# Will this change to a Trainium2 kernel pass its check?

The kernel runs 3 model parts in a row (gemma1b, dsv2, olmo1) on the 8 cores of one Trainium2 chip. It is written with Tile and Bass and kept as a source tree under src/, which a build step joins into one file. The check builds it, runs it in the instruction-level simulator with the race detector on, and compares the outputs with a reference. The source before the change passes.

## The change

~~~diff
--- a/src/common/ffn.py
+++ b/src/common/ffn.py
@@ -1,5 +1,5 @@
 from src.common.consts import ALU
-def lift(nc, s, banks, tiles, depth, gate, up, moving, act_fn, act, hidden, columns, split=0):
+def lift(nc, s, banks, tiles, depth, gate, up, moving, act_fn, act, hidden, columns, split=0, root=None):
     pe, sc, dve = s.pe, s.act, s.dve
     ring, counts, fulls = 3 if split else len(banks), [], {}
     def products(bank, at, w, m, ks):
@@ -22,15 +22,31 @@
                 nc.tensor.wait_ge(dve.sem, counts[i - ring])
             products(bank, 0, gate, m, range(depth))
             fulls[i] = pe.up(products(bank, 256, up, m, range(depth)))
-        nc.scalar.wait_ge(pe.sem, fulls[i])
-        if i >= ring:
-            nc.scalar.wait_ge(dve.sem, counts[i - ring])
-        lit = sc.up(nc.scalar.activation(act(i % ring)[:rows, :columns], bank[:rows, :columns], act_fn))
+        into, got = act(i % ring)[:rows, :columns], bank[:rows, :columns]
+        if root is not None:
+            nc.vector.wait_ge(pe.sem, fulls[i])
+            if i >= ring:
+                nc.vector.wait_ge(dve.sem, counts[i - ring])
+            nc.scalar.wait_ge(dve.sem, dve.up(times_root(nc, into, got, root)))
+        else:
+            nc.scalar.wait_ge(pe.sem, fulls[i])
+            if i >= ring:
+                nc.scalar.wait_ge(dve.sem, counts[i - ring])
+        lit = sc.up(nc.scalar.activation(into, got if root is None else into, act_fn))
         nc.vector.wait_ge(sc.sem, lit)
         counts.append(dve.up(nc.vector.tensor_tensor(hidden(m), act(i % ring)[:rows, :columns], second[:rows, at : at + columns], ALU.mult)))
         if i + ring >= len(tiles) and (not split or len(tiles) <= ring):
             s.free(dve, counts[-1], bank, *[second] * bool(wide))
     return counts
+def times_root(nc, out, gates, root):
+    rows, cores = out.shape[0], root.shape[1]
+    root = root[:rows]
+    if len(out.shape) == 2:
+        split = lambda ap: ap.rearrange("p (c t) -> p c t", c=cores)
+    else:
+        split = lambda ap: ap.rearrange("p i (c t) -> p i c t", c=cores)
+        root = root.unsqueeze(1).to_broadcast([rows, out.shape[1], *root.shape[1:]])
+    return nc.vector.tensor_tensor(split(out), split(gates), root, ALU.mult)
 def lift_waiting(nc, s, tiles, depth, gate, up, moving, place, columns):
     for i in tiles:
         bank, at = place(i)
@@ -38,17 +54,26 @@
             for k in range(depth):
                 last = nc.tensor.matmul(bank[: w(i, k).shape[-1], first : first + columns], w(i, k), moving(k), start=k == 0, stop=k == depth - 1)
     return s.pe.up(last)
-def leave_waiting(nc, s, groups, columns, act_fn, act, hidden):
-    ring, counts = act.shape[1], []
+def leave_waiting(nc, s, groups, columns, act_fn, act, hidden, root):
+    ring, dve, lit, counts = act.shape[1], s.dve, [], []
+    def views(j):
+        bank, tiles, rows = groups[j]
+        got = bank[:rows, : 2 * columns * len(tiles)].rearrange("p (i w c) -> p i w c", i=len(tiles), w=2)
+        return act[:rows, j % ring, : columns * len(tiles)].rearrange("p (i c) -> p i c", i=len(tiles)), got
+    def ready(j):
+        into, got = views(j)
+        if j >= ring:
+            nc.vector.wait_ge(dve.sem, counts[j - ring])
+        nc.scalar.wait_ge(dve.sem, dve.up(times_root(nc, into, got[:, :, 0, :], root)))
+        lit.append(s.act.up(nc.scalar.activation(into, into, act_fn)))
+    ready(0)
     for j, (bank, tiles, rows) in enumerate(groups):
-        n = len(tiles)
-        got = bank[:rows, : 2 * columns * n].rearrange("p (i w c) -> p i w c", i=n, w=2)
-        lit = act[:rows, j % ring, : columns * n].rearrange("p (i c) -> p i c", i=n)
-        if j >= ring:
-            nc.scalar.wait_ge(s.dve.sem, counts[j - ring])
-        nc.vector.wait_ge(s.act.sem, s.act.up(nc.scalar.activation(lit, got[:, :, 0, :], act_fn)))
-        counts.append(s.dve.up(nc.vector.tensor_tensor(hidden(tiles)[:rows], lit, got[:, :, 1, :], ALU.mult)))
-        s.free(s.dve, counts[-1], bank)
+        if j + 1 < len(groups):
+            ready(j + 1)
+        into, got = views(j)
+        nc.vector.wait_ge(s.act.sem, lit[j])
+        counts.append(dve.up(nc.vector.tensor_tensor(hidden(tiles)[:rows], into, got[:, :, 1, :], ALU.mult)))
+        s.free(dve, counts[-1], bank)
 def lower(nc, s, banks, outs, depth, down, hidden, ready, out, columns, view, halves=None, between=None, beside=None, sent=()):
     pe, sc, dve = s.pe, s.act, s.dve
     ring, freed, last_of = len(banks), [], {}
--- a/src/gemma1b/attn_out.py
+++ b/src/gemma1b/attn_out.py
@@ -1,12 +1,14 @@
-from src.common.consts import ALU, GELU, gain
+from src.common.consts import ALU, EPS, GELU, gain
 from src.common import norms
 from src.gemma1b.config import FIRST, HEADS, OWN, SPLIT, TILES, TURN
 def run(env, m):
     nc, lanes, c, b = env.nc, env.lanes, env.c, env.banks
-    uses = [m.ysums0, m.ysums1, c.ident, m.sq, m.xg, m.rs, m.rs2, m.t, m.xt, m.x1, m.x1b, m.h2, m.h2c, c.ones, c.gain, c.eps, *b[4:8]]
+    uses = [m.ysums0, m.ysums1, c.ident, m.sq, m.xg, m.rs, m.root, m.eps2, m.t, m.xt, m.xtg, m.ygg, m.gg, m.x1, m.x1b, m.h2, m.h2c, c.ones, c.gain, c.eps, *b[4:8]]
     with lanes.section("gemma.attn_out", uses) as s:
         s.warm()
         pe, act, dve = s.pe, s.act, s.dve
+        both = dve.up(nc.vector.tensor_tensor(m.gg[:], gain(c, "gemma1b_g_a2"), gain(c, "gemma1b_g_m"), ALU.mult))
+        xtg = dve.up(nc.vector.tensor_tensor(m.xtg[:], m.xt[:], norms.over_tokens(gain(c, "gemma1b_g_m"), OWN), ALU.mult))
         place = b[6][:, : OWN * TILES].rearrange("p (s n t) -> p s n t", s=2, n=TILES)
         for a, z, sums in ((0, SPLIT, m.ysums0), (SPLIT, TILES, m.ysums1)):
             for i in range(2):
@@ -20,28 +22,31 @@
         nc.tensor.wait_ge(act.sem, sq)
         total = pe.up(norms.total(nc, c.ones, b[7][:, :OWN], lambda k: m.sq[:, k, :], TILES))
         nc.vector.wait_ge(act.sem, sq)
-        gains = gain(c, "gemma1b_g_a2").unsqueeze(2).unsqueeze(3).to_broadcast([128, TILES, 2, TURN])
-        yg = dve.up(nc.vector.tensor_tensor(halves(m.xg[:]), y, gains, ALU.mult))
+        nc.vector.wait_ge(dve.sem, xtg)
+        for out, gains in ((m.ygg, m.gg[:]), (m.xg, gain(c, "gemma1b_g_a2"))):
+            yg = dve.up(nc.vector.tensor_tensor(halves(out[:]), y, gains.unsqueeze(2).unsqueeze(3).to_broadcast([128, TILES, 2, TURN]), ALU.mult))
         root = norms.root(nc, s, m.rs[:], b[7][:, :OWN], c.eps[:, 0:1], (pe, total))
         nc.vector.wait_ge(act.sem, root)
         nc.vector.wait_ge(dve.sem, yg)
-        groups, roots, gained = (slice(0, FIRST), slice(FIRST, OWN)), [], []
-        for g, out in zip(groups, (m.x1, m.x1b)):
-            n = g.stop - g.start
-            t = dve.up(nc.vector.tensor_tensor(m.t[:, :, g], m.xg[:, :, g], norms.over_tiles(m.rs[:, g], TILES), ALU.mult))
-            nc.vector.wait_ge(dve.sem, t)
+        groups = slice(0, FIRST), slice(FIRST, OWN)
+        times = lambda ap, g: nc.vector.tensor_tensor(m.t[:, :, g], ap[:, :, g], norms.over_tiles(m.rs[:, g], TILES), ALU.mult)
+        for g, out in zip(groups, (m.h2, m.h2c)):
+            nc.vector.wait_ge(dve.sem, dve.up(times(m.ygg, g)))
+            sent = dve.up(nc.vector.tensor_tensor(out[:], m.xtg[:, :, g], m.t[:, :, g], ALU.add))
+            s.free(dve, sent, out)
+        for g, out, bank in zip(groups, (m.x1, m.x1b), (b[5], b[4])):
+            nc.vector.wait_ge(dve.sem, sent)
+            nc.vector.wait_ge(dve.sem, dve.up(times(m.xg, g)))
             x1 = dve.up(nc.vector.tensor_tensor(out[:], m.xt[:, :, g], m.t[:, :, g], ALU.add))
             nc.scalar.wait_ge(dve.sem, x1)
             sq = act.up(norms.squares(nc, m.sq[:, :, g], out[:]))
-            nc.vector.wait_ge(dve.sem, x1)
-            gained.append(dve.up(nc.vector.tensor_tensor(m.xg[:, :, g], out[:], norms.over_tokens(gain(c, "gemma1b_g_m"), n), ALU.mult)))
             nc.tensor.wait_ge(act.sem, sq)
-            total = pe.up(norms.total(nc, c.ones, b[5][:, g] if g.start == 0 else b[4][:, g], lambda k: m.sq[:, k, g], TILES))
-            roots.append(norms.root(nc, s, m.rs2[:, g], b[5][:, g] if g.start == 0 else b[4][:, g], c.eps[:, 0:1], (pe, total)))
+            total = pe.up(norms.total(nc, c.ones, bank[:, g], lambda k: m.sq[:, k, g], TILES))
+            root = norms.root(nc, s, m.root[:, g], bank[:, g], c.eps[:, 0:1], (pe, total))
+        s.free(act, root, m.root)
         nc.scalar.preload_act_table_set(GELU)
-        for i, out in enumerate((m.h2, m.h2c)):
-            nc.vector.wait_ge(act.sem, roots[i])
-            nc.vector.wait_ge(dve.sem, gained[i])
-            s.free(dve, dve.up(nc.vector.tensor_tensor(out[:], m.xg[:, :, groups[i]], norms.over_tiles(m.rs2[:, groups[i]], TILES), ALU.mult)), out)
-        s.tick(dve)
+        nc.vector.wait_ge(act.sem, root)
+        for g, bank in zip(groups, (b[5], b[4])):
+            dve.up(nc.vector.tensor_scalar(m.eps2[:, g], bank[:, g], EPS[0], EPS[0], ALU.add, ALU.mult))
+        s.tick(act)
 
--- a/src/gemma1b/ffn.py
+++ b/src/gemma1b/ffn.py
@@ -10,10 +10,10 @@
 def _weights(m):
     gate = lambda i, k: m.gate[:, k, AT[i] : AT[i] + ROWS[i]]
     return gate, lambda i, k: m.up0[:, k, AT[i] : AT[i] + ROWS[i]] if k < LATE else m.up1[:, k - LATE, AT[i] : AT[i] + ROWS[i]]
-def _lift(nc, s, m, banks, tiles, hid, moving, columns):
+def _lift(nc, s, m, banks, tiles, hid, moving, columns, root):
     return ffn.lift(
         nc, s, banks, tiles, TILES, *_weights(m), moving,
-        ACT.Gelu_apprx_tanh, lambda i: m.act[:, i, :], lambda i: hid[: ROWS[i], i, :], columns,
+        ACT.Gelu_apprx_tanh, lambda i: m.act[:, i, :], lambda i: hid[: ROWS[i], i, :], columns, root=root,
     )
 def _down(m):
     return lambda n, k: m.down0[: ROWS[k], k, 128 * n : 128 * n + 128] if n < SPLIT else m.down1[: ROWS[k], k, 128 * (n - SPLIT) : 128 * (n - SPLIT) + 128]
@@ -25,11 +25,11 @@
     )
 def first(env, m, more, late):
     nc, b = env.nc, env.banks
-    uses = [m.hall, m.gate, m.up0, m.up1, m.down0, m.down1, m.act, m.hida, m.parta0, m.parta1, *b[:7]]
+    uses = [m.hall, m.roots, m.gate, m.up0, m.up1, m.down0, m.down1, m.act, m.hida, m.parta0, m.parta1, *b[:7]]
     uses += {id(t): t for t in more}.values()
     with env.lanes.section("gemma.ffn", uses) as s:
         s.warm()
-        ready = _lift(nc, s, m, b[0:3], TILES_ROWS, m.hida, lambda k: m.hall[:, :, k, :], 8 * FIRST)
+        ready = _lift(nc, s, m, b[0:3], TILES_ROWS, m.hida, lambda k: m.hall[:, :, k, :], 8 * FIRST, m.roots[:, :, :FIRST])
         out = ffn.in_halves(SPLIT, m.parta0, m.parta1)
         _lower(nc, s, m, b[3:7], range(TILES), m.hida, out, ready, 8 * FIRST, (SPLIT, m.parta0, m.parta1), lambda i: late(s, i))
 def lift_waiting(env, m, *tiles):
@@ -39,8 +39,8 @@
         ffn.lift_waiting(env.nc, s, tiles, TILES, *_weights(m), lambda k: m.hallc[:, :, k, :], place.get, MORE)
 def leave_waiting(env, m):
     groups = [(env.banks[b], tiles, ROWS[tiles[-1]]) for b, tiles in WAIT.items()]
-    with env.lanes.section("gemma.leave", [m.act, m.hidb, *(bank for bank, _, _ in groups)]) as s:
-        ffn.leave_waiting(env.nc, s, groups, MORE, ACT.Gelu_apprx_tanh, m.act, lambda tiles: m.hidb[:, tiles[0] : tiles[-1] + 1, :])
+    with env.lanes.section("gemma.leave", [m.act, m.hidb, m.roots, *(bank for bank, _, _ in groups)]) as s:
+        ffn.leave_waiting(env.nc, s, groups, MORE, ACT.Gelu_apprx_tanh, m.act, lambda tiles: m.hidb[:, tiles[0] : tiles[-1] + 1, :], m.roots[:, :, FIRST:])
 def lower_waiting(env, m):
     banks = [env.banks[i] for i in LOWER_WAIT]
     work = lambda s: ffn.lower_waiting(env.nc, s, range(len(banks) * 4), len(ROWS), _down(m), lambda k: m.hidb[: ROWS[k], k, :], lambda n: (banks[n // 4], MORE * (n % 4)), MORE)
--- a/src/gemma1b/fold.py
+++ b/src/gemma1b/fold.py
@@ -22,10 +22,13 @@
     nc, c, bank = env.nc, env.c, env.banks[6 if second else 5]
     t, sq, yg = _view(m, second)
     x1 = m.x1b if second else m.x1
-    with env.lanes.section("gemma.folded", [m.fold, m.fsq, m.rs2, x1, out, c.ones, c.eps, bank]) as s:
+    eps2 = m.eps2[:, FIRST:] if second else m.eps2[:, :FIRST]
+    with env.lanes.section("gemma.folded", [m.fold, m.fsq, m.rs2, m.eps2, x1, out, c.ident, c.ones, bank]) as s:
         s.warm()
-        total = s.pe.up(norms.total(nc, c.ones, bank[:, :t], lambda k: sq[:, k, :], TILES))
-        root = norms.root(nc, s, m.rs2[:, :t], bank[:, :t], c.eps[:, 0:1], (s.pe, total))
+        nc.tensor.matmul(bank[:, :t], c.ident[:, :], eps2, start=True, stop=False)
+        for k in range(TILES):
+            last = nc.tensor.matmul(bank[:, :t], c.ones[:, :], sq[:, k, :], start=False, stop=k == TILES - 1)
+        root = norms.root(nc, s, m.rs2[:, :t], bank[:, :t], 0.0, (s.pe, s.pe.up(last)))
         nc.vector.wait_ge(s.act.sem, root)
         scaled = s.dve.up(nc.vector.tensor_tensor(yg, yg, norms.over_tiles(m.rs2[:, :t], TILES), ALU.mult))
         nc.vector.wait_ge(s.dve.sem, scaled)
--- a/src/gemma1b/plan.py
+++ b/src/gemma1b/plan.py
@@ -50,6 +50,12 @@
     "x1b": (CONST + 1920, [128, 9, 16], F32),
     "hall": (A + 32800, [128, 8, 9, 32], BF16),
     "hallc": (A + 37408, [128, 8, 9, 16], BF16),
+    "roots": (A + 13280, [128, 8, 48], F32),
+    "eps2": (A + 14816, [128, 48], BF16),
+    "root": (A + 14912, [128, 48], F32),
+    "xtg": (A + 20544, [128, 9, 48], F32),
+    "ygg": (A + 22272, [128, 9, 48], F32),
+    "gg": (A + 24000, [128, 9], F32),
     "act": (A, [128, 3, 256], F32),
     "hida": (A + 3072, [128, 7, 256], BF16),
     "hidb": (A + 52096, [128, 7, 128], BF16),
--- a/src/schedule.py
+++ b/src/schedule.py
@@ -58,7 +58,7 @@
     rows = g_entry.own_rows(env.ins, g, pid), g_entry.query_rows(env.ins, g, pid)
     stream.run(([rows[0]], setup.own_angles(env.ins, t, pid), [wv], [rows[1]], [wq], setup.query_angles(env.ins, env.c, t, pid)))
     setup.identity(nc, env.lanes, env.c, t)
-    with Round(tc, [g.kvall[:], g.ysums0[:], g.ysums1[:], g.hall[:], g.hallc[:]]) as r:
+    with Round(tc, [g.kvall[:], g.ysums0[:], g.ysums1[:], g.hall[:], g.hallc[:], g.roots[:]]) as r:
         g_entry.own(env, g, t)
         setup.fill_gains(nc, env.lanes, env.arena, env.c, t)
         setup.fill_own(nc, env.lanes, env.arena, env.c, t)
@@ -77,13 +77,14 @@
         g_mix.run(env, g)
         r.scatter(1, g.yhead0[:])
         r.scatter(2, g.yhead1[:])
-        stream.sent(env.lanes, arrived=[g.ysums0, g.ysums1])
+        stream.sent(env.lanes)
         stream.gate()
         stream.batch(lifts[2])
         g_attn_out.run(env, g)
         r.gather(3, g.h2[:])
+        stream.sent(env.lanes, [g.pause])
         r.gather(4, g.h2c[:])
-        stream.sent(env.lanes, arrived=[g.hall])
+        r.gather(5, g.root[:], "R p t -> S p R t")
         ffn.warm(env, env.banks[7], g.gate, 5)
         setup.fill_rest(nc, env.lanes, env.arena, env.c, t)
 def gemma_ffn(env, g, d):
~~~

## Review

The diff alters one Round and its stream.sent calls in src/schedule.py, drops the arrived lists, adds a third gather after attn_out, and passes the tile pause to a stream.sent. Which tiles stand as Round slots, in what order do sends, scatters and gathers run, and what follows gemma_attention in the schedule?

~~~text
$ cat -n src/schedule.py | sed -n '40,118p'
40	    d = env.arena.lay("dsv2", d_plan.TABLE)
41	    o = env.arena.lay("olmo", o_plan.TABLE)
42	    t = setup.place(nc, env.arena)
43	    with tc.manual_schedule():
44	        gemma_attention(env, g, d, t)
45	        gemma_ffn(env, g, d)
46	        dsv2_attention(env, d, g, o)
47	        dsv2_out(env, d, g, o)
48	        dsv2_ffn(env, d, g, o)
49	        tail(env, g, d, o, outs)
50	def gemma_attention(env, g, d, t):
51	    nc, tc, stream = env.nc, env.tc, env.stream
52	    wk0, wk1, wq, wv, wo = g_layer.attention_loads(env, g)
53	    nc.scalar.preload_act_table_set(LOG_EXP)
54	    pid = nc.sync.partition_id()
55	    norm, *gains = setup.first_gains(env.ins, t)
56	    for loads in ([norm], [wk0], [wk1], gains):
57	        stream.batch(*loads, queue=nc.scalar)
58	    rows = g_entry.own_rows(env.ins, g, pid), g_entry.query_rows(env.ins, g, pid)
59	    stream.run(([rows[0]], setup.own_angles(env.ins, t, pid), [wv], [rows[1]], [wq], setup.query_angles(env.ins, env.c, t, pid)))
60	    setup.identity(nc, env.lanes, env.c, t)
61	    with Round(tc, [g.kvall[:], g.ysums0[:], g.ysums1[:], g.hall[:], g.hallc[:]]) as r:
62	        g_entry.own(env, g, t)
63	        setup.fill_gains(nc, env.lanes, env.arena, env.c, t)
64	        setup.fill_own(nc, env.lanes, env.arena, env.c, t)
65	        g_keys.run(env, g, t)
66	        r.gather(0, g.kvo[:])
67	        stream.sent(env.lanes)
68	        stream.gate()
69	        lifts = g_layer.lift_loads(env, g)
70	        stream.run(([wo], [lifts[0]], [lifts[1]]))
71	        setup.fill_queries(nc, env.lanes, env.arena, env.c, t)
72	        setup.mask(nc, env.lanes, env.c, t)
73	        g_queries.run(env, g)
74	        g_entry.residual(env, g)
75	        g_scores.run(env, g)
76	        setup.load_rest(nc, env.ins, env.c, t)
77	        g_mix.run(env, g)
78	        r.scatter(1, g.yhead0[:])
79	        r.scatter(2, g.yhead1[:])
80	        stream.sent(env.lanes, arrived=[g.ysums0, g.ysums1])
81	        stream.gate()
82	        stream.batch(lifts[2])
83	        g_attn_out.run(env, g)
84	        r.gather(3, g.h2[:])
85	        r.gather(4, g.h2c[:])
86	        stream.sent(env.lanes, arrived=[g.hall])
87	        ffn.warm(env, env.banks[7], g.gate, 5)
88	        setup.fill_rest(nc, env.lanes, env.arena, env.c, t)
89	def gemma_ffn(env, g, d):
90	    stream = env.stream
91	    stream.gate()
92	    down0, down1 = g_layer.lower_loads(env, g)
93	    more = d_layer.attention_loads(env, d)
94	    stream.run((down0, down1, [more["w_q"]], [more["w_kv"]], [more["w_lift"]], more["w_o"]))
95	    d_ffn.prepare(env, d.gate0, d.gate1, d.up0)
96	    d_keys.prepare(env, d)
97	    tensors, queries = d_layer.fold(env, d)
98	    def late(s, i):
99	        if i == 3:
100	            env.nc.scalar.preload_act_table_set(LOG_EXP)
101	        elif i > 4:
102	            queries(s, [i - 5])
103	    g_ffn.first(env, g, tensors, late)
104	def dsv2_attention(env, d, g, o):
105	    nc, tc, stream = env.nc, env.tc, env.stream
106	    lifts = d_layer.lift_loads(env, d)
107	    with Round(tc, [g.sumsa0[:], g.sumsa1[:], d.yall[:], d.latall[:]]) as r:
108	        r.scatter(0, g.parta0[:])
109	        r.scatter(1, g.parta1[:])
110	        stream.sent(env.lanes)
111	        stream.gate()
112	        stream.batch(lifts[0])
113	        g_ffn.lift_waiting(env, g, 0, 1, 2)
114	        g_fold.start(env, g, 0)
115	        g_fold.start(env, g, 1)
116	        g_fold.finish(env, g, False, d.y0a)
117	        g_ffn.lift_waiting(env, g, 3)
118	        r.gather(2, d.y0a[:])
~~~

The diff places six new tiles in src/gemma1b/plan.py: roots, eps2, root, xtg, ygg and gg, all at offsets from A. What else lies at A + 13280 to A + 14912 and at A + 20544 to A + 24000, and where is pause placed?

~~~text
$ cat -n src/gemma1b/plan.py | sed -n '1,80p'
1	from src.common.arena import BF16, CONST, F32, WEIGHT as W, WORK as A
2	TABLE = {
3	    "wk0": (W, [128, 4, 256], BF16),
4	    "wk1": (W + 2048, [128, 5, 256], BF16),
5	    "wv": (W + 4608, [128, 9, 256], BF16),
6	    "wq": (W + 9216, [128, 9, 256], BF16),
7	    "wo": (W + 13824, [128, 2, 1152], BF16),
8	    "gate": (W + 22080, [128, 9, 864], BF16),
9	    "up0": (W + 37632, [128, 4, 864], BF16),
10	    "up1": (W + 44544, [128, 5, 864], BF16),
11	    "down0": (W + 53184, [128, 7, 640], BF16),
12	    "down1": (W + 62144, [128, 7, 512], BF16),
13	    "xo": (A, [128, 1152], BF16),
14	    "xt": (A + 2304, [128, 9, 48], F32),
15	    "sq": (A + 4032, [128, 9, 48], BF16),
16	    "xg": (A + 4896, [128, 9, 48], F32),
17	    "rs": (A + 49600, [128, 48], F32),
18	    "kprod": (A + 6624, [128, 4, 48], F32),
19	    "ksq": (A + 7392, [128, 2, 48], BF16),
20	    "krs": (A + 7584, [128, 48], F32),
21	    "kvo": (A + 7776, [128, 4, 48], BF16),
22	    "kvall": (A + 8160, [128, 8, 4, 48], BF16),
23	    "xgo": (A + 11232, [128, 9, 48], BF16),
24	    "xq": (W + 69312, [128, 2, 1152], BF16),
25	    "sqq": (W + 73920, [128, 9, 192], BF16),
26	    "xgq": (A + 20544, [128, 9, 192], BF16),
27	    "vt": (A + 47008, [128, 2, 384], BF16),
28	    "v": (A + 43168, [128, 3, 256], BF16),
29	    "qprod": (A + 15168, [128, 4, 192], F32),
30	    "qsq": (A + 18240, [128, 2, 192], BF16),
31	    "rq": (A + 19008, [128, 2], F32),
32	    "rs2": (A + 19072, [128, 48], F32),
33	    "pause": (W + 79744, [128, 1024], BF16),
34	    "qt": (A + 19776, [128, 2, 192], BF16),
35	    "sm": (A + 20544, [128, 2, 384], F32),
36	    "p": (A + 23616, [128, 2, 384], BF16),
37	    "qraw": (A + 25920, [128, 2, 192], F32),
38	    "kraw": (A + 27456, [128, 2, 48], F32),
39	    "pt": (A + 28224, [128, 3, 192], BF16),
40	    "st": (A + 29376, [128, 16], F32),
41	    "mix": (A + 29440, [128, 2, 192], BF16),
42	    "yhead0": (A + 15168, [128, 8, 5, 24], BF16),
43	    "yhead1": (A + 17088, [128, 8, 4, 24], BF16),
44	    "ysums0": (A + 49792, [128, 8, 5, 24], BF16),
45	    "ysums1": (A + 51712, [128, 8, 4, 24], BF16),
46	    "t": (A + 30208, [128, 9, 48], F32),
47	    "h2": (A + 31936, [128, 9, 32], BF16),
48	    "h2c": (A + 32512, [128, 9, 16], BF16),
49	    "x1": (A + 45280, [128, 9, 32], F32),
50	    "x1b": (CONST + 1920, [128, 9, 16], F32),
51	    "hall": (A + 32800, [128, 8, 9, 32], BF16),
52	    "hallc": (A + 37408, [128, 8, 9, 16], BF16),
53	    "act": (A, [128, 3, 256], F32),
54	    "hida": (A + 3072, [128, 7, 256], BF16),
55	    "hidb": (A + 52096, [128, 7, 128], BF16),
56	    "parta0": (A + 6912, [128, 8, 5, 32], BF16),
57	    "parta1": (A + 9472, [128, 8, 4, 32], BF16),
58	    "partb": (A, [128, 8, 9, 16], BF16),
59	    "sumsa0": (A + 20544, [128, 8, 5, 32], BF16),
60	    "sumsa1": (A + 23104, [128, 8, 4, 32], BF16),
61	    "sumsb": (A + 49792, [128, 8, 9, 16], BF16),
62	    "fold": (A + 11520, [128, 9, 32], F32),
63	    "fsq": (A + 12672, [128, 9, 32], BF16),
64	    "nat": (A + 20736, [128, 1152], BF16),
65	}
~~~

The plan shows roots at A+13280 with 1536 bytes, to A+14816, then eps2 and root; gemma's rows at those bytes end at 13248 (fsq) and begin again at 15168 (yhead0), and pause lies in W. The schedule shows g_ffn.first and g_fold running after this round. Where is leave_waiting called, and where are the tiles of other tables with A offsets from 10000 to 15999?

~~~text
$ grep -rnE '"[a-z_0-9]+": \((A|WORK|WORK_AT) \+ 1[0-5][0-9]{3},|"[a-z_0-9]+": \(A( \+ [0-9]{1,4})?,|leave_waiting\(|^class (Round|Stream|Lanes)|def sent|\.pause' src
src/olmo1/plan.py:10:    "mean": (A + 3264, [128, 6], F32),
src/olmo1/plan.py:11:    "cen": (A + 2496, [128, 16, 6], F32),
src/olmo1/plan.py:12:    "cg": (A + 2880, [128, 16, 6], F32),
src/olmo1/plan.py:16:    "hall": (A + 13280, [128, 8, 16, 6], BF16),
src/olmo1/plan.py:18:    "qk": (A + 14816, [128, 192], BF16),
src/olmo1/plan.py:19:    "turned": (A + 15200, [128, 192], F32),
src/olmo1/plan.py:20:    "qr": (A + 15968, [128, 192], BF16),
src/olmo1/plan.py:27:    "ps": (A + 11520, [128, 128], BF16),
src/olmo1/plan.py:28:    "pt": (A + 11776, [128, 2, 96], BF16),
src/olmo1/plan.py:35:    "rows": (A + 7424, [128, 1792], BF16),
src/gemma1b/plan.py:13:    "xo": (A, [128, 1152], BF16),
src/gemma1b/plan.py:14:    "xt": (A + 2304, [128, 9, 48], F32),
src/gemma1b/plan.py:15:    "sq": (A + 4032, [128, 9, 48], BF16),
src/gemma1b/plan.py:16:    "xg": (A + 4896, [128, 9, 48], F32),
src/gemma1b/plan.py:18:    "kprod": (A + 6624, [128, 4, 48], F32),
src/gemma1b/plan.py:19:    "ksq": (A + 7392, [128, 2, 48], BF16),
src/gemma1b/plan.py:20:    "krs": (A + 7584, [128, 48], F32),
src/gemma1b/plan.py:21:    "kvo": (A + 7776, [128, 4, 48], BF16),
src/gemma1b/plan.py:22:    "kvall": (A + 8160, [128, 8, 4, 48], BF16),
src/gemma1b/plan.py:23:    "xgo": (A + 11232, [128, 9, 48], BF16),
src/gemma1b/plan.py:29:    "qprod": (A + 15168, [128, 4, 192], F32),
src/gemma1b/plan.py:42:    "yhead0": (A + 15168, [128, 8, 5, 24], BF16),
src/gemma1b/plan.py:53:    "act": (A, [128, 3, 256], F32),
src/gemma1b/plan.py:54:    "hida": (A + 3072, [128, 7, 256], BF16),
src/gemma1b/plan.py:56:    "parta0": (A + 6912, [128, 8, 5, 32], BF16),
src/gemma1b/plan.py:57:    "parta1": (A + 9472, [128, 8, 4, 32], BF16),
src/gemma1b/plan.py:58:    "partb": (A, [128, 8, 9, 16], BF16),
src/gemma1b/plan.py:62:    "fold": (A + 11520, [128, 9, 32], F32),
src/gemma1b/plan.py:63:    "fsq": (A + 12672, [128, 9, 32], BF16),
src/gemma1b/ffn.py:40:def leave_waiting(env, m):
src/gemma1b/ffn.py:43:        ffn.leave_waiting(env.nc, s, groups, MORE, ACT.Gelu_apprx_tanh, m.act, lambda tiles: m.hidb[:, tiles[0] : tiles[-1] + 1, :])
src/schedule.py:127:        g_ffn.leave_waiting(env, g)
src/schedule.py:154:        stream.sent(env.lanes, [g.pause])
src/common/stream.py:1:class Stream:
src/common/stream.py:7:    def sent(self, lanes, pause=(), arrived=()):
src/common/order.py:100:class Lanes:
src/common/ffn.py:41:def leave_waiting(nc, s, groups, columns, act_fn, act, hidden):
src/common/exchange.py:4:class Round:
src/dsv2/plan.py:20:    "xga": (A + 13280, [128, 16, 6], F32),
src/dsv2/plan.py:21:    "xgb": (A + 13664, [128, 16, 26], F32),
(47 lines in all)
~~~

The schedule lines read so far stop at the gather of y0a in dsv2_attention, with the second fold and the waiting groups still to come. Where do leave_waiting, the second fold and the writers of dsv2 tiles stand relative to each other, and thus until when must roots and eps2 live?

~~~text
$ cat -n src/schedule.py | sed -n '113,175p'
113	        g_ffn.lift_waiting(env, g, 0, 1, 2)
114	        g_fold.start(env, g, 0)
115	        g_fold.start(env, g, 1)
116	        g_fold.finish(env, g, False, d.y0a)
117	        g_ffn.lift_waiting(env, g, 3)
118	        r.gather(2, d.y0a[:])
119	        tensors, queries = d_layer.fold(env, d)
120	        d_latent.run(env, d, (tensors, lambda s: queries(s, range(FOLDED, GEMMA_TILES))))
121	        r.gather(3, d.lat[:])
122	        stream.sent(env.lanes)
123	        stream.gate()
124	        stream.run([load] for load in lifts[1:3])
125	        g_ffn.lift_waiting(env, g, 4, 5, 6)
126	        nc.scalar.preload_act_table_set(GELU)
127	        g_ffn.leave_waiting(env, g)
128	        d_ffn.prepare(env, d.up1)
129	        d_ffn.prepare_lower(env, d)
130	        stream.batch(lifts[3])
131	        nc.scalar.preload_act_table_set(LOG_EXP)
132	        d_queries.squares(env, d)
133	        d_queries.products(env, d)
134	        d_queries.turn(env, d)
135	        d_keys.rotary(env, d)
136	        d_keys.run(env, d)
137	    env.nc.gpsimd.tensor_copy(env.c.y0t[:, :, :OWN], d.y0a[:])
138	    d_scores.run(env, d, g_ffn.lower_waiting(env, g))
139	def dsv2_out(env, d, g, o):
140	    stream = env.stream
141	    with Round(env.tc, [d.sumsx[:], d.sums0[:], d.sums1[:], d.hall2a[:], d.hall2b[:], g.sumsb[:]]) as r:
142	        d_mix.start(env, d)
143	        r.scatter(0, d.partx[:])
144	        d_mix.products(env, d, 0)
145	        r.scatter(1, d.part0[:])
146	        d_mix.products(env, d, 1)
147	        r.scatter(2, d.part1[:])
148	        d_attn_out.run(env, d, False)
149	        r.gather(3, d.h2a[:])
150	        g_ffn.leave_lower(env, g)
151	        r.scatter(5, g.partb[:])
152	        d_attn_out.run(env, d, True)
153	        r.gather(4, d.h2b[:])
154	        stream.sent(env.lanes, [g.pause])
155	        env.nc.scalar.preload_act_table_set(SILU)
156	        d_ffn.lift(env, d)
157	def dsv2_ffn(env, d, g, o):
158	    stream = env.stream
159	    stream.gate()
160	    stream.run(d_layer.lower_loads(env, d))
161	    more = o_layer.loads(env, o)
162	    stream.run((more["k"][:2], more["k"][2:]))
163	    env.nc.scalar.preload_act_table_set(LOG_EXP)
164	    g_fold.start(env, g)
165	    d_ffn.pack_more(env, d)
166	    g_fold.finish(env, g, True, env.c.y0t)
167	    env.nc.scalar.preload_act_table_set(SILU)
168	    d_ffn.lift_piece(env, d, 0, 3, split=SPLIT)
169	    d_ffn.lower(env, d)
170	    g_output.rows(env, g)
171	def settle(env, *last):
172	    env.nc.sync.clobber_nop([env.nc.sync.lower_ap(t[:]) for t in last])
173	def tail(env, g, d, o, outs):
174	    nc, tc = env.nc, env.tc
175	    y0, y1 = g_output.buffer(env), d_output.buffers(env)
~~~

The greps show dsv2's xga at A+13280 and xgb at A+13664, on the bytes of roots and eps2, and leave_waiting at line 127, while the second fold's finish, called at line 166 of src/schedule.py, still reads eps2. In src/dsv2/plan.py, what are the shapes of xga, xgb and their neighbours, and so which bytes overlap eps2 columns FIRST onward?

~~~text
$ cat -n src/dsv2/plan.py | sed -n '1,75p'
1	from src.common.arena import BF16, CONST, F32, WEIGHT as W, WORK as A
2	TABLE = {
3	    "wkv": (W + 69312, [128, 16, 576], BF16),
4	    "wq": (W + 87744, [128, 16, 384], BF16),
5	    "wqr": (W + 100032, [128, 9, 128], BF16),
6	    "lift": (W + 104128, [128, 4, 512], BF16),
7	    "wo": (W + 108224, [128, 2, 2048], BF16),
8	    "gate0": (W + 116480, [128, 5568], BF16),
9	    "gate1": (W + 127616, [128, 5568], BF16),
10	    "up0": (W, [128, 5568], BF16),
11	    "up1": (W + 11136, [128, 5568], BF16),
12	    "down0": (W + 22272, [128, 6, 1024], BF16),
13	    "down1": (W + 34560, [128, 6, 1024], BF16),
14	    "wtmp": (A + 39712, [128, 2, 384], F32),
15	    "y0a": (CONST + 5536, [128, 9, 32], BF16),
16	    "yall": (W + 138752, [128, 8, 9, 32], BF16),
17	    "sqall": (W + 143360, [128, 9, 256], BF16),
18	    "rsq": (A + 53952, [128, 2], F32),
19	    "yg": (A + 25152, [128, 16, 32], BF16),
20	    "xga": (A + 13280, [128, 16, 6], F32),
21	    "xgb": (A + 13664, [128, 16, 26], F32),
22	    "sq": (A + 15328, [128, 9, 32], BF16),
23	    "sqa": (A + 15328, [128, 16, 6], BF16),
24	    "sqb": (A + 15520, [128, 16, 26], BF16),
25	    "lv": (A + 13280, [128, 4, 256], BF16),
26	    "rs": (A + 17376, [128, 32], F32),
27	    "lat": (A + 17504, [128, 5, 32], BF16),
28	    "latg": (A + 17824, [128, 4, 32], F32),
29	    "lsq": (A + 18336, [128, 4, 32], BF16),
30	    "lrs": (A + 18592, [128, 32], F32),
31	    "mixa": (A + 18720, [128, 2, 48], BF16),
32	    "mixb": (A + 18912, [128, 2, 208], BF16),
33	    "latall": (A + 29920, [128, 8, 5, 32], BF16),
34	    "q": (A + 32480, [128, 3, 256], BF16),
35	    "kn": (A + 34016, [128, 2, 256], BF16),
36	    "kr": (A + 16352, [128, 2, 256], BF16),
37	    "v": (A + 36064, [128, 2, 256], BF16),
38	    "t": (A + 47008, [128, 2, 256], F32),
39	    "kt": (A + 20736, [128, 2, 256], F32),
40	    "sm": (W + 146944, [128, 4, 256], F32),
41	    "st": (A + 53888, [128, 16], F32),
42	    "p": (W + 138752, [128, 4, 256], BF16),
43	    "pt": (W + 144896, [128, 2, 2, 256], BF16),
44	    "partx": (A + 37088, [128, 8, 16, 6], BF16),
45	    "part0": (A + 38624, [128, 8, 8, 26], BF16),
46	    "part1": (A + 41952, [128, 8, 8, 26], BF16),
47	    "sumsx": (A + 22848, [128, 8, 16, 6], BF16),
48	    "sums0": (A + 24384, [128, 8, 8, 26], BF16),
49	    "sums1": (A + 27712, [128, 8, 8, 26], BF16),
50	    "x1": (A + 32480, [128, 16, 32], F32),
51	    "h2a": (A + 16352, [128, 16, 6], BF16),
52	    "h2b": (A + 16544, [128, 16, 26], BF16),
53	    "hall2a": (A + 3328, [128, 8, 16, 6], BF16),
54	    "hall2b": (A + 4864, [128, 8, 16, 26], BF16),
55	    "ha": (A + 17504, [128, 16, 48], BF16),
56	    "hb0": (A + 37088, [128, 8, 208], BF16),
57	    "hb1": (A + 40416, [128, 8, 208], BF16),
58	    "act": (A + 34560, [128, 3, 208], F32),
59	    "hida": (A + 19744, [128, 6, 48], BF16),
60	    "hidb": (A, [128, 6, 208], BF16),
61	    "parta": (A + 23232, [128, 8, 16, 6], BF16),
62	    "sumsa": (A + 24768, [128, 8, 16, 6], BF16),
63	    "partb0": (A + 37920, [128, 8, 8, 26], BF16),
64	    "partb1": (A + 41248, [128, 8, 8, 26], BF16),
65	    "sumsb0": (A + 44576, [128, 8, 8, 26], BF16),
66	    "sumsb1": (A + 47904, [128, 8, 8, 26], BF16),
67	    "y1t": (A + 51232, [128, 16, 32], BF16),
68	    "nat0": (A + 23232, [128, 1024], BF16),
69	    "nat1": (A + 20736, [128, 1024], BF16),
70	}
~~~

The schedule calls d_attn_out.run at lines 148 and 152, before the second fold at line 164; the tiles named xga and xgb in src/dsv2/plan.py are likely used there. Which lines of src/dsv2/attn_out.py write them, and with what sections and extents?

~~~text
$ cat -n src/dsv2/attn_out.py | sed -n '1,60p'
1	from src.common import ffn, norms
2	from src.common.consts import ALU, gain
3	from src.dsv2.config import FIRST, GEMMA_TILES as G, OWN, SPLIT, TILES
4	from src.dsv2.ffn import pack as ffn_pack
5	def run(env, m, second):
6	    nc, lanes, c, b = env.nc, env.lanes, env.c, env.banks
7	    a, z = (FIRST, OWN) if second else (0, FIRST)
8	    t = z - a
9	    parts, n = ((m.sums0, m.sums1), SPLIT) if second else ((m.sumsx,), TILES)
10	    xg, sq, out = (m.xgb, m.sqb, m.h2b) if second else (m.xga, m.sqa, m.h2a)
11	    banks, total = ((b[7], b[5]), b[6]) if second else ((b[0],), b[1])
12	    uses = [*parts, m.x1, sq, xg, m.rs, out, m.y0a, c.ident, c.ones, c.gain, c.eps, total, *banks] + [m.hall2a, m.ha] * second
13	    with lanes.section("dsv2.attn_out", uses) as s:
14	        pe, act, dve = s.pe, s.act, s.dve
15	        s.warm()
16	        fulls = [ffn.fold(nc, pe, c.ident, bank[:, : n * t], lambda r: sums[:, r, :, :]) for bank, sums in zip(banks, parts)]
17	        squared = []
18	        for i, (full, bank) in enumerate(zip(fulls, banks)):
19	            y = bank[:, : n * t].rearrange("p (n t) -> p n t", n=n)
20	            nc.vector.wait_ge(pe.sem, full)
21	            for first, last, res in ((0, G, 0), (G, TILES, G)):
22	                first, last = max(first, n * i), min(last, n * i + n)
23	                if first < last:
24	                    residual = m.y0a[:, first - res : last - res, a:z]
25	                    x1 = dve.up(nc.vector.tensor_tensor(m.x1[:, first:last, a:z], residual, y[:, first - n * i : last - n * i, :], ALU.add))
26	            tiles = slice(n * i, n * i + n)
27	            nc.scalar.wait_ge(dve.sem, x1)
28	            squared.append(act.up(norms.squares(nc, sq[:, tiles, :], m.x1[:, tiles, a:z])))
29	            nc.vector.wait_ge(dve.sem, x1)
30	            gains = norms.over_tokens(gain(c, "dsv2_g_m")[:, tiles], t)
31	            scaled = dve.up(nc.vector.tensor_tensor(xg[:, tiles, :], m.x1[:, tiles, a:z], gains, ALU.mult))
32	        for k in range(TILES):
33	            if k % n == 0:
34	                nc.tensor.wait_ge(act.sem, squared[k // n])
35	            last = nc.tensor.matmul(total[:, :t], c.ones[:, :], sq[:, k, :], start=k == 0, stop=k == TILES - 1)
36	        root = norms.root(nc, s, m.rs[:, a:z], total[:, :t], c.eps[:, 2:3], (pe, pe.up(last)))
37	        if second:
38	            s.free(dve, ffn_pack(nc, s, m), m.ha)
39	        nc.vector.wait_ge(act.sem, root)
40	        nc.vector.wait_ge(dve.sem, scaled)
41	        s.free(dve, dve.up(nc.vector.tensor_tensor(out[:], xg[:], norms.over_tiles(m.rs[:, a:z], TILES), ALU.mult)), out)
42	        s.tick(dve)
~~~

The schedule calls g_fold.start for the second fold at line 164, after both d_attn_out.run calls; the two calls for the first fold, at lines 114 and 115, come before them. In src/gemma1b/fold.py, which columns and function read eps2 after the change, and is the reader part of start or of finish?

~~~text
$ cat -n src/gemma1b/fold.py | sed -n '1,50p'
1	from src.common import ffn, norms
2	from src.common.consts import ALU, gain
3	from src.gemma1b.config import FIRST, OWN, SPLIT, TILES
4	PARTS = ((0, SPLIT), (SPLIT, TILES))
5	def _view(m, second):
6	    a, z = (FIRST, OWN) if second else (0, FIRST)
7	    return z - a, m.fsq[:, :, : z - a], m.fold[:, :, : z - a]
8	def start(env, m, part=None):
9	    nc, c, second = env.nc, env.c, part is None
10	    t, sq, yg = _view(m, second)
11	    (a, z), sums, bank = ((0, TILES), m.sumsb, env.banks[7]) if second else (PARTS[part], (m.sumsa0, m.sumsa1)[part], env.banks[7 - part])
12	    with env.lanes.section("gemma.fold", [sums, m.fold, m.fsq, c.ident, c.gain, bank]) as s:
13	        s.warm()
14	        full = ffn.fold(nc, s.pe, c.ident, bank[:, : (z - a) * t], lambda r: sums[:, r, :, :])
15	        y = bank[:, : (z - a) * t].rearrange("p (n t) -> p n t", n=z - a)
16	        nc.scalar.wait_ge(s.pe.sem, full)
17	        got = s.act.up(norms.squares(nc, sq[:, a:z, :], y))
18	        s.free(s.act, got, m.fsq)
19	        nc.vector.wait_ge(s.act.sem, got)
20	        s.dve.up(nc.vector.tensor_tensor(yg[:, a:z, :], y, norms.over_tokens(gain(c, "gemma1b_g_m2")[:, a:z], t), ALU.mult))
21	def finish(env, m, second, out):
22	    nc, c, bank = env.nc, env.c, env.banks[6 if second else 5]
23	    t, sq, yg = _view(m, second)
24	    x1 = m.x1b if second else m.x1
25	    with env.lanes.section("gemma.folded", [m.fold, m.fsq, m.rs2, x1, out, c.ones, c.eps, bank]) as s:
26	        s.warm()
27	        total = s.pe.up(norms.total(nc, c.ones, bank[:, :t], lambda k: sq[:, k, :], TILES))
28	        root = norms.root(nc, s, m.rs2[:, :t], bank[:, :t], c.eps[:, 0:1], (s.pe, total))
29	        nc.vector.wait_ge(s.act.sem, root)
30	        scaled = s.dve.up(nc.vector.tensor_tensor(yg, yg, norms.over_tiles(m.rs2[:, :t], TILES), ALU.mult))
31	        nc.vector.wait_ge(s.dve.sem, scaled)
32	        dst = out[:, :, FIRST:] if out is c.y0t else out[:]
33	        s.free(s.dve, s.dve.up(nc.vector.tensor_tensor(dst, yg, x1[:], ALU.add)), out)
34	        s.tick(s.dve)
~~~

The diff leaves bytes of eps2 to be read in the second fold, which the lines seen so far place after d_attn_out. To bound the overlap, where in src is FIRST defined, and which lines of the whole tree name xga, xgb, rs2 or x1b?

~~~text
$ grep -rnE '\bxg[ab]\b|\bFIRST\b.*=|\brs2\b|\bx1b\b|eps2' src
src/gemma1b/config.py:5:FIRST = 32
src/gemma1b/plan.py:32:    "rs2": (A + 19072, [128, 48], F32),
src/gemma1b/plan.py:50:    "x1b": (CONST + 1920, [128, 9, 16], F32),
src/gemma1b/fold.py:24:    x1 = m.x1b if second else m.x1
src/gemma1b/fold.py:25:    with env.lanes.section("gemma.folded", [m.fold, m.fsq, m.rs2, x1, out, c.ones, c.eps, bank]) as s:
src/gemma1b/fold.py:28:        root = norms.root(nc, s, m.rs2[:, :t], bank[:, :t], c.eps[:, 0:1], (s.pe, total))
src/gemma1b/fold.py:30:        scaled = s.dve.up(nc.vector.tensor_tensor(yg, yg, norms.over_tiles(m.rs2[:, :t], TILES), ALU.mult))
src/gemma1b/attn_out.py:6:    uses = [m.ysums0, m.ysums1, c.ident, m.sq, m.xg, m.rs, m.rs2, m.t, m.xt, m.x1, m.x1b, m.h2, m.h2c, c.ones, c.gain, c.eps, *b[4:8]]
src/gemma1b/attn_out.py:29:        for g, out in zip(groups, (m.x1, m.x1b)):
src/gemma1b/attn_out.py:40:            roots.append(norms.root(nc, s, m.rs2[:, g], b[5][:, g] if g.start == 0 else b[4][:, g], c.eps[:, 0:1], (pe, total)))
src/gemma1b/attn_out.py:45:            s.free(dve, dve.up(nc.vector.tensor_tensor(out[:], m.xg[:, :, groups[i]], norms.over_tiles(m.rs2[:, groups[i]], TILES), ALU.mult)), out)
src/dsv2/mix.py:41:            lambda n: part[:, :, n - SPLIT * half, :], 8 * (OWN - FIRST), lambda bank: bank.rearrange("p (c t) -> p c t", c=8), sent=part,
src/dsv2/config.py:9:FIRST = 6
src/dsv2/plan.py:20:    "xga": (A + 13280, [128, 16, 6], F32),
src/dsv2/plan.py:21:    "xgb": (A + 13664, [128, 16, 26], F32),
src/dsv2/ffn.py:56:        _lower(nc, s, m, b[:4], range(TILES), m.hida, lambda n: m.parta[:, :, n, :], (), 8 * FIRST, sent=m.parta)
src/dsv2/ffn.py:75:        _lower(nc, s, m, b[5:8], range(first, last), m.hidb, lambda n: parts[n // SPLIT][:, :, n % SPLIT, :], (), 8 * (OWN - FIRST), beside[1](s), (SPLIT, *parts) if len(halves) > 1 else None, parts[1] if last == TILES else ())
src/dsv2/attn_out.py:10:    xg, sq, out = (m.xgb, m.sqb, m.h2b) if second else (m.xga, m.sqa, m.h2a)
~~~

eps2 columns 32 to 47 lie at A+14880 to A+14912, inside dsv2's xgb (A+13664 to A+15328) and lv (A+13280 to A+15328); line 31 of src/dsv2/attn_out.py writes xgb on the vector engine. How do src/common/arena.py's tables map overlapping tiles, as one tensor or as many?

~~~text
$ grep -rnE . src/common/arena.py
1:from types import SimpleNamespace
2:from concourse import mybir
3:BF16, F32 = mybir.dt.bfloat16, mybir.dt.float32
4:CONST, WORK, WEIGHT, END = 0, 7616, 61696, 212800
5:class Arena:
6:    def __init__(self, nc, stack):
7:        self.nc = nc
8:        self.base = -(-nc.sbuf_base // 64) * 64
9:        self.slab = stack.enter_context(nc.sbuf_tensor("arena", [128, END // 4], F32, align_bytes=64))
10:        assert nc.sbuf_base - self.base >= END, (nc.sbuf_base, self.base)
11:        self.banks = [stack.enter_context(nc.psum_tensor(f"bank{i}", [128, 512], F32)) for i in range(8)]
12:    def lay(self, prefix, table):
13:        out = {}
14:        for name, (at, shape, dtype) in table.items():
15:            size = 2 if dtype == BF16 else 4
16:            for n in shape[1:]:
17:                size *= n
18:            assert at % 32 == 0 and at + size <= END, (prefix, name, at, size)
19:            out[name] = self.nc.alloc_sbuf_tensor_at(f"{prefix}_{name}", shape, dtype, offset=self.base + at)
20:        return SimpleNamespace(**out)
21:def half(bank):
22:    return bank[:, :].bitcast(BF16)
~~~

The grep placed the class Lanes at line 100 of src/common/order.py; its section method takes a list of tiles, uses. What does a section do with the tiles in its uses?

~~~text
$ cat -n src/common/order.py | sed -n '85,164p'
85	        self.engines.section = None
86	        if exc[0] is None:
87	            for name in ENGINES.values():
88	                getattr(self.engines, name).flush()
89	            named = set(self.done)
90	            for t in self.uses:
91	                for line, n in self._users(t[:].tensor.name) if id(t) not in self.early else ():
92	                    while (line.sem, n) in named and n < line.n:
93	                        n += 1
94	                    self.done.setdefault((line.sem, n), []).append(t[:])
95	            for line in self.lines.values():
96	                assert not line.open, (self.name, line.open)
97	                if line.n:
98	                    self.done.setdefault((line.sem, line.n), [])
99	        return self.ctx.__exit__(*exc)
100	class Lanes:
101	    RING = 4
102	    def __init__(self, tc, engines):
103	        self.tc, self.engines, self.turn = tc, engines, 0
104	        self.sets = [{e: tc.alloc_semaphore(f"lane_{e}{i}") for e in ENGINES} for i in range(self.RING)]
105	    def section(self, name, uses):
106	        sems = self.sets[self.turn % self.RING]
107	        self.turn += 1
108	        return Section(self.tc, self.engines, name, sems, uses)
~~~

Lines 12 to 20 of src/common/arena.py give each name a separate tensor at a fixed offset, so xgb and eps2 are two tensors on the same bytes; the lines of Section read here record semaphore counts for its uses. The diff also adds gather 5 with a pattern string; does src/common/exchange.py accept it, with what slot and index for roots?

~~~text
$ cat -n src/common/exchange.py | sed -n '1,60p'
1	from concourse import mybir
2	from concourse.libnrt import get_dma_mask_from_physical, logical_to_physical_core_id, PhysicalAddress
3	CHIP = [list(range(8))]
4	class Round:
5	    OPEN = 3
6	    def __init__(self, tc, into):
7	        self.tc, self.into, self.open = tc, into, []
8	    def __enter__(self):
9	        self.ctx = self.tc.collective(replica_groups=CHIP, shared_outs=self.into, sems=2 * len(self.into))
10	        self.cc = self.ctx.__enter__()
11	        return self
12	    def __exit__(self, *exc):
13	        if exc[0] is None:
14	            self._end(0)
15	        return self.ctx.__exit__(*exc)
16	    def _end(self, but):
17	        while len(self.open) > but:
18	            sem, mine = self.open.pop(0)
19	            self.cc.wait_inc(sem, self.tc.nc.gpsimd.remote_dma_broadcast_local_sem_inc, acquire_for_writing=[mine], block_collective=True)
20	    def _send(self, i, mine, **how):
21	        self._end(self.OPEN)
22	        ended = self.cc.sems[len(self.into) + i]
23	        count = self.cc.remote_dma_broadcast_einops(self.into[i], mine, remote_sem=self.cc.sems[i], local_sem=ended, **how)
24	        self.open.append((ended, mine))
25	        self.cc.wait_inc(self.cc.sems[i], count, acquire=[self.into[i]])
26	    def gather(self, i, mine, pattern="R p n t -> S p R n t"):
27	        self._send(i, mine, repeat=pattern)
28	    def scatter(self, i, mine, pattern="R p S n t -> S p R n t"):
29	        self._send(i, mine, rearrange=pattern)
30	    def last_send(self):
31	        return self.cc.last_trigger
32	    def to_rank0(self, i, mine, place):
33	        tc, cc, every = self.tc, self.cc, self.into[i]
34	        for arm in tc.SwitchCoreId(engines=[mybir.EngineType.Pool], n=128):
35	            rank = arm.logical % 8
36	            if rank:
37	                pid, rid, mask = _route(arm, 0)
38	                cc.remote_dma(place(rank), mine, remote_sem=cc.sems[i], pid=pid, routing_id=rid, dma_engine_mask=mask)
39	            else:
40	                phys = [logical_to_physical_core_id(arm.logical + r, arm.node_id_4) for r in range(8)]
41	                total = sum(get_dma_mask_from_physical(p, phys[0]).bit_count() for p in phys[1:])
42	                cc.wait_inc(cc.sems[i], total, acquire=[every])
43	def _route(arm, rank):
44	    phys = logical_to_physical_core_id(arm.logical - arm.logical % 8 + rank, arm.node_id_4)
45	    to = PhysicalAddress.from_phys(phys, node_id=arm.node_id_4)
46	    return to.pnc, to.rid, get_dma_mask_from_physical(int(arm) % 128, phys)
47	def on_rank0(tc, body):
48	    for arm in tc.SwitchCoreId(engines=[mybir.EngineType.SP], n=128):
49	        if arm.logical % 8 == 0:
50	            body()
~~~

The earlier grep placed sent at line 7 of src/common/stream.py, with pause and arrived as arguments. The diff drops both arrived lists and sends with pause between gathers 3 and 4 in gemma_attention. Which waits do pause and arrived set, and can the next gather or gate block on them?

~~~text
$ cat -n src/common/stream.py | sed -n '1,60p'
1	class Stream:
2	    DEPTH = 8
3	    def __init__(self, tc):
4	        self.tc, self.turn = tc, 0
5	        self.sems = [tc.alloc_semaphore(f"stream{i}") for i in range(self.DEPTH)]
6	        self.left, self.ticks, self.need = tc.alloc_semaphore("left"), 0, 0
7	    def sent(self, lanes, pause=(), arrived=()):
8	        pool = self.tc.nc.gpsimd
9	        if arrived:
10	            pool.keepalive_nop([pool.lower_ap(t[:]) for t in arrived])
11	        with lanes.section("sent", list(pause[:1])) as s:
12	            s.pool.up(self.tc.nc.gpsimd.nop())
13	            for t in pause:
14	                self.tc.nc.gpsimd.wait_ge(s.pool.sem, s.pool.n)
15	                s.pool.up(self.tc.nc.gpsimd.memset(t[:], 0.0))
16	            self.tc.nc.gpsimd.nop().then_inc(self.left, 1)
17	        self.ticks += 1
18	    def gate(self):
19	        self.need = self.ticks
20	    def batch(self, *loads, queue=None):
21	        queue = queue or self.tc.nc.sync
22	        sem = self.sems[self.turn % self.DEPTH]
23	        loads = list(loads)
24	        tensors = list({id(load[0]): load[0] for load in loads}.values())
25	        with self.tc.tile_critical(name=f"load{self.turn}", done={(sem, 16 * len(loads)): [t[:] for t in tensors]}):
26	            if self.need:
27	                queue.wait_ge(self.left, self.need)
28	                self.need = 0
29	            for tensor, source, *dst in loads:
30	                queue.dma_start(dst[0] if dst else tensor[:], source).then_inc(sem, 16)
31	        self.turn += 1
32	    def run(self, batches):
33	        for loads in batches:
34	            self.batch(*loads)
35	def pieces(tensor, source, cuts, dst=None):
36	    dst = tensor[:] if dst is None else dst
37	    edges = [0, *cuts, source.shape[1]]
38	    return [(tensor, source[:, a:z, :], dst[:, a:z, :]) for a, z in zip(edges, edges[1:])]
~~~

Round takes a slot and pattern per gather, and sent's pause is a pool memset. Round._end waits for earlier sends, and a batch after gate waits on left. Open: whether Tile accepts the roots pattern, who else held roots' bytes before the round, and lanes reuse. Decided: xgb covers eps2 columns 32 to 47 (A+14880 to A+14912) before the second fold reads them. Does the check report that read?

## Verdict

1. The change adds the tile eps2: attn_out of gemma1b writes it (A+14816, 96 bytes, to A+14912) in two column groups, and fold.finish reads it by matmul with c.ident; its second call reads columns FIRST = 32 onward, bytes A+14880 to A+14912.
2. Before, fold.finish used the constant c.eps (src/gemma1b/fold.py:28), so nothing had to live there until the second fold.
3. Now eps2 must last to src/schedule.py:166. In src/dsv2/plan.py:21 xgb has 16*26*4 = 1664 bytes from A+13664, to A+15328; it covers those bytes. src/dsv2/attn_out.py:31 writes xgb in d_attn_out.run(env, d, True), src/schedule.py:152, before line 166. lv (plan line 25, A+13280 to A+15328) covers them too.
4. src/common/arena.py:19 allocates each name as its own tensor at a fixed offset, so no placement moves eps2. Listing it in the section does not restore the bytes. The read meets another tensor's bytes: a bad read.
5. roots (A+13280 to A+14816) is last read in leave_waiting, schedule line 127, before attn_out at 148; the writer of lv was not read, so that stays open. Gather 5 indexes the sixth slot of the Round; its pattern, earlier holders of roots' bytes and the dropped arrived lists are open, weighed as less likely.

Forecast: bad read.

## The check

~~~text
tile_stack_gemma1b_dsv2_olmo1.py: 48 modules, 2081 lines
E   concourse.bass_interp.WorkerFailure: Worker process crashed during simulation: 1 (exit code 1), 2 (exit code 1), 3 (exit code 1), 4 (exit code 1), 5 (exit code 1), 6 (exit code 1), 7 (exit code 1), 8 (exit code 1)
E   Worker 1 raised RuntimeError: Attempt to read data for sbuf tensor timed_kernel/gemma_eps2_162 (id: 75) accessed memory that's potentially conflicting with
E     - timed_kernel/dsv2_xgb_197 (debug: Some(OpDebugInfo(OpDebugInfoData { op_name: None, tensorizer_id: None, filename: Some("tile_stack_gemma1b_dsv2_olmo1.py"), lineno: Some(22), bass_funcname: Some("common_arena__Arena.lay"), kernel_name: Some("test_tile_stack_gemma1b_dsv2_olmo1:timed_kernel"), 
E    [len(self.mem_ids) = 211]
E   caused by RuntimeError: in instruction I-2397: OpDebugInfo(OpDebugInfoData { op_name: None, tensorizer_id: None, filename: Some("tile_stack_gemma1b_dsv2_olmo1.py"), lineno: Some(87), bass_funcname: Some("common_order__Engine.__getattr__.<locals>.call"), kernel_name: Some("test_tile_stack_gemma1b_dsv2_olmo1:timed_kernel"), 
E   (The other workers' errors are in this exception's `raised`, and on stderr.)
1 failed
~~~

## Finding the cause

The run stopped on eps2 read where xgb was last written, as the offsets had shown; the waits were not named. One possible cure is 96 bytes that no other tile writes until the second fold, and x1b and y0a already lie in CONST. Which tiles lie in CONST, at what offsets and sizes?

~~~text
$ grep -rnE 'CONST\b' src
src/gemma1b/plan.py:1:from src.common.arena import BF16, CONST, F32, WEIGHT as W, WORK as A
src/gemma1b/plan.py:50:    "x1b": (CONST + 1920, [128, 9, 16], F32),
src/common/arena.py:4:CONST, WORK, WEIGHT, END = 0, 7616, 61696, 212800
src/common/consts.py:3:from src.common.arena import BF16, CONST, F32
src/common/consts.py:15:    "ident": (CONST, [128, 128], BF16),
src/common/consts.py:16:    "ones": (CONST + 256, [128, 128], BF16),
src/common/consts.py:17:    "ident32": (CONST + 512, [128, 128], F32),
src/common/consts.py:18:    "turn32": (CONST + 1024, [128, 128], BF16),
src/common/consts.py:19:    "turn64": (CONST + 1280, [128, 128], BF16),
src/common/consts.py:20:    "gain": (CONST + 1536, [128, ROWS], F32),
src/common/consts.py:21:    "mask1": (CONST + 1920, [128, 2, 384], BF16),
src/common/consts.py:22:    "mask2": (CONST + 3456, [128, 2, 256], BF16),
src/common/consts.py:23:    "cos2": (CONST + 4480, [128, 256], BF16),
src/common/consts.py:24:    "sin2": (CONST + 4992, [128, 256], BF16),
src/common/consts.py:25:    "pos": (CONST + 5504, [128, 6], F32),
src/common/consts.py:26:    "eps": (CONST + 7424, [128, 6], F32),
src/common/consts.py:27:    "ones32": (CONST + 7456, [128, 1], F32),
src/common/consts.py:28:    "weights2": (CONST + 7488, [128, 2], BF16),
src/common/consts.py:29:    "cs1": (CONST + 5536, [128, 2, 48], BF16),
src/common/consts.py:30:    "csq": (CONST + 5728, [128, 2, 192], BF16),
src/common/consts.py:31:    "y0t": (CONST + 6528, [128, 9, 48], BF16),
src/dsv2/plan.py:1:from src.common.arena import BF16, CONST, F32, WEIGHT as W, WORK as A
src/dsv2/plan.py:15:    "y0a": (CONST + 5536, [128, 9, 32], BF16),
~~~

The tiles of constants in env.c are likely set near the start of src/common/consts.py, which the diff imports EPS and gain from. What are the shapes and offsets of the constants there, and is there a gap of 96 bytes?

~~~text
$ cat -n src/common/consts.py | sed -n '1,60p'
1	import math
2	from concourse import mybir
3	from src.common.arena import BF16, CONST, F32
4	ALU, ACT = mybir.AluOpType, mybir.ActivationFunctionType
5	FAR = -1e30
6	D1, D2 = math.sqrt(1152.0), math.sqrt(2048.0)
7	GAINS = {
8	    "gemma1b_g_a": (0, 9, 1.0, 1.0), "gemma1b_g_a2": (9, 9, 1.0, D1), "gemma1b_g_m": (18, 9, 1.0, D1), "gemma1b_g_m2": (27, 9, 1.0, D1),
9	    "gemma1b_g_kn": (36, 2, 0.0, 16.0), "gemma1b_g_qn": (38, 2, 0.0, 1.0),
10	    "dsv2_g_a": (40, 16, 0.0, 1.0), "dsv2_g_m": (56, 16, 0.0, D2), "dsv2_g_c": (72, 4, 0.0, math.sqrt(512.0)), "olmo1_g_a": (76, 16, 0.0, D2),
11	}
12	LATER = 40
13	ROWS = 94
14	TABLE = {
15	    "ident": (CONST, [128, 128], BF16),
16	    "ones": (CONST + 256, [128, 128], BF16),
17	    "ident32": (CONST + 512, [128, 128], F32),
18	    "turn32": (CONST + 1024, [128, 128], BF16),
19	    "turn64": (CONST + 1280, [128, 128], BF16),
20	    "gain": (CONST + 1536, [128, ROWS], F32),
21	    "mask1": (CONST + 1920, [128, 2, 384], BF16),
22	    "mask2": (CONST + 3456, [128, 2, 256], BF16),
23	    "cos2": (CONST + 4480, [128, 256], BF16),
24	    "sin2": (CONST + 4992, [128, 256], BF16),
25	    "pos": (CONST + 5504, [128, 6], F32),
26	    "eps": (CONST + 7424, [128, 6], F32),
27	    "ones32": (CONST + 7456, [128, 1], F32),
28	    "weights2": (CONST + 7488, [128, 2], BF16),
29	    "cs1": (CONST + 5536, [128, 2, 48], BF16),
30	    "csq": (CONST + 5728, [128, 2, 192], BF16),
31	    "y0t": (CONST + 6528, [128, 9, 48], BF16),
32	}
33	EPS = [1152 * 1e-6, 256 * 1e-12, 2048 * 1e-6, 512 * 1e-12, 1e-6]
34	LOG_EXP, GELU, SILU = "natural_log_exp_and_others", "gelu_apprx_tanh_and_others", "silu_and_others"
35	def gain(c, name):
36	    first, rows, _, _ = GAINS[name]
37	    return c.gain[:, first : first + rows]
~~~

The tables show weights2 ending at CONST+7492 and WORK at 7616, so 96 bytes from CONST+7520 stand outside the CONST tiles of all files. Tables on WORK or WEIGHT, and raw allocations, could still reach there. Which lines of src lay a table, allocate, or place anything by an expression on the arena?

~~~text
$ grep -rnE '\.lay\(|alloc_sbuf|sbuf_tensor|arena\.(slab|base)|slab|import .*(WORK|WEIGHT|END)|\((A|W|WORK|WEIGHT) -' src
src/olmo1/plan.py:1:from src.common.arena import BF16, F32, WEIGHT as W, WORK as A
src/gemma1b/plan.py:1:from src.common.arena import BF16, CONST, F32, WEIGHT as W, WORK as A
src/schedule.py:39:    g = env.arena.lay("gemma", g_plan.TABLE)
src/schedule.py:40:    d = env.arena.lay("dsv2", d_plan.TABLE)
src/schedule.py:41:    o = env.arena.lay("olmo", o_plan.TABLE)
src/common/arena.py:9:        self.slab = stack.enter_context(nc.sbuf_tensor("arena", [128, END // 4], F32, align_bytes=64))
src/common/arena.py:19:            out[name] = self.nc.alloc_sbuf_tensor_at(f"{prefix}_{name}", shape, dtype, offset=self.base + at)
src/common/setup.py:3:from src.common.arena import BF16, F32, WEIGHT, half
src/common/setup.py:24:    t = arena.lay("setup", TEMPS)
src/common/env.py:11:        self.c = self.arena.lay("const", consts.TABLE)
src/dsv2/plan.py:1:from src.common.arena import BF16, CONST, F32, WEIGHT as W, WORK as A
~~~

The lines of Section read so far record done entries for each used tile not in early. After a move of eps2, its write on the vector engine and its read in the second fold must still be ordered, and the change ends attn_out with tick on act. What do free, tick and the entry of a Section in src/common/order.py do?

~~~text
$ cat -n src/common/order.py | sed -n '1,80p'
1	ENGINES = {"pe": "tensor", "act": "scalar", "dve": "vector", "pool": "gpsimd"}
2	class Engine:
3	    def __init__(self, engines, line, engine):
4	        self.engines, self.line, self.engine, self.waits = engines, line, engine, []
5	    def wait_ge(self, sem, count):
6	        if self.engines.section:
7	            self.waits.append((sem, count))
8	            self.engines.section.lines[self.line].learn(sem, count)
9	        else:
10	            self.engine.wait_ge(sem, count)
11	    def flush(self):
12	        for sem, count in self.waits:
13	            self.engine.wait_ge(sem, count)
14	        self.waits = []
15	    def __getattr__(self, name):
16	        op = getattr(self.engine, name)
17	        section = self.engines.section
18	        if not section or not callable(op):
19	            return op
20	        def call(*args, **kwargs):
21	            first, self.waits = self.waits[:1], self.waits[1:]
22	            self.flush()
23	            ins = op(*args, **kwargs)
24	            for sem, count in first:
25	                ins.wait_op(sem, count, "sem-ge")
26	            section.lines[self.line].touch(ins, [*args, *kwargs.values()])
27	            return ins
28	        return call if name not in ("lower_ap", "preload_act_table_set") else op
29	class Engines:
30	    def __init__(self, nc):
31	        self.nc, self.section = nc, None
32	        for line, name in ENGINES.items():
33	            setattr(self, name, Engine(self, line, getattr(nc, name)))
34	    def __getattr__(self, name):
35	        return getattr(self.nc, name)
36	class Line:
37	    def __init__(self, section, sem):
38	        self.section, self.sem, self.n = section, sem, 0
39	        self.order, self.open, self.last = {}, [], {}
40	        self.known, self.marks = {}, [{}]
41	    def learn(self, sem, count):
42	        for line in self.section.lines.values():
43	            if line.sem is sem:
44	                seen = {**(line.marks[count] if count <= line.n else {}), line: count}
45	                self.known |= {other: max(n, self.known.get(other, 0)) for other, n in seen.items()}
46	    def touch(self, ins, operands):
47	        self.order[ins.ins.name] = at = len(self.order)
48	        self.open += [(at, x.tensor.name) for x in operands if hasattr(x, "tensor")]
49	    def up(self, ins):
50	        ins.then_inc(self.sem, 1)
51	        self.n += 1
52	        at = self.order.get(ins.ins.name, -1)
53	        self.last |= {name: self.n for i, name in self.open if i <= at}
54	        self.open = [(i, name) for i, name in self.open if i > at]
55	        self.marks.append({**self.known, self: self.n})
56	        return self.n
57	class Section:
58	    def __init__(self, tc, engines, name, sems, uses):
59	        self.tc, self.engines, self.name, self.uses, self.done = tc, engines, name, list(uses), {}
60	        self.lines = {e: Line(self, sems[e]) for e in ENGINES}
61	        self.early = set()
62	    def __enter__(self):
63	        self.pe, self.act, self.dve, self.pool = self.lines.values()
64	        self.ctx = self.tc.tile_critical(name=self.name, done=self.done)
65	        self.ctx.__enter__()
66	        self.engines.section = self
67	        return self
68	    def free(self, line, count, *tensors):
69	        self.done.setdefault((line.sem, count), []).extend(t[:] for t in tensors)
70	        self.early |= {id(t) for t in tensors}
71	    def warm(self):
72	        self.pool.up(self.tc.nc.gpsimd.nop())
73	    def tick(self, line):
74	        engine = getattr(self.engines, next(ENGINES[e] for e in ENGINES if self.lines[e] is line))
75	        engine.wait_ge(line.sem, line.n)
76	        line.up(engine.nop())
77	    def _users(self, name):
78	        users = [(line, line.last[name]) for line in self.lines.values() if name in line.last]
79	        users = users or [(line, line.n) for line in self.lines.values() if line.n]
80	        for line, n in users:
~~~

The reviewed offsets put lv of src/dsv2/plan.py at A+13280 too, over roots. Its writers were not read, and a roots read after one would stop the run next. Which lines of src/dsv2 name lv, and in which stage does each one stand?

~~~text
$ grep -rnE '\blv\b|m\.roots|\.root\b\[' src
src/gemma1b/ffn.py:28:    uses = [m.hall, m.roots, m.gate, m.up0, m.up1, m.down0, m.down1, m.act, m.hida, m.parta0, m.parta1, *b[:7]]
src/gemma1b/ffn.py:32:        ready = _lift(nc, s, m, b[0:3], TILES_ROWS, m.hida, lambda k: m.hall[:, :, k, :], 8 * FIRST, m.roots[:, :, :FIRST])
src/gemma1b/ffn.py:42:    with env.lanes.section("gemma.leave", [m.act, m.hidb, m.roots, *(bank for bank, _, _ in groups)]) as s:
src/gemma1b/ffn.py:43:        ffn.leave_waiting(env.nc, s, groups, MORE, ACT.Gelu_apprx_tanh, m.act, lambda tiles: m.hidb[:, tiles[0] : tiles[-1] + 1, :], m.roots[:, :, FIRST:])
src/gemma1b/attn_out.py:45:            root = norms.root(nc, s, m.root[:, g], bank[:, g], c.eps[:, 0:1], (pe, total))
src/schedule.py:87:        r.gather(5, g.root[:], "R p t -> S p R t")
src/dsv2/plan.py:25:    "lv": (A + 13280, [128, 4, 256], BF16),
src/dsv2/keys.py:5:    with env.lanes.section("dsv2.rotary", [m.latall, m.lv, m.kr, m.kt, c.turn32, c.cos2, c.sin2, b[1]]) as s:
src/dsv2/keys.py:11:        s.free(pool, pool.up(nc.gpsimd.tensor_copy(m.lv[:].rearrange("p k (c j) -> p c k j", c=8), m.latall[:, :, :L, :])), m.lv)
src/dsv2/keys.py:23:    with env.lanes.section("dsv2.keys", [m.latall, m.lv, m.lift, m.kn, m.v, *b]) as s:
src/dsv2/keys.py:34:                last = nc.tensor.matmul(b[2 + i][:, :256], m.lv[:, k, 128 * i : 128 * i + 128], w, start=k == 0, stop=k == L - 1)
~~~

The grep shows tables laid only in schedule.py, setup.py and env.py; src/common/setup.py and src/olmo1/plan.py do not import CONST, and weights2 ends at CONST+7492, so CONST+7520 to CONST+7616 is free and aligned. Line.touch notes operands by tensor name. lv is written at schedule line 135, after leave_waiting. Does the run pass with eps2 there?

The message names a read of gemma_eps2 whose bytes dsv2_xgb had taken over. The change places eps2 at A+14816 with 96 bytes and writes it in gemma1b's attn_out. Its columns 32 to 47, A+14880 to A+14912, are read by the added c.ident matmul in src/gemma1b/fold.py, in the second fold.finish at src/schedule.py:166. Before that, lv (A+13280 to A+15328) is written at src/dsv2/keys.py:11, called from schedule line 135, and xgb (A+13664 to A+15328) at src/dsv2/attn_out.py:31, called from schedule line 152. The first fold, at schedule line 116, comes before both. The line of the change that sets it off is the eps2 entry of src/gemma1b/plan.py: the tile's life outlasts its place.

~~~diff
--- a/src/gemma1b/plan.py
+++ b/src/gemma1b/plan.py
@@ -51,7 +51,7 @@
     "hall": (A + 32800, [128, 8, 9, 32], BF16),
     "hallc": (A + 37408, [128, 8, 9, 16], BF16),
     "roots": (A + 13280, [128, 8, 48], F32),
-    "eps2": (A + 14816, [128, 48], BF16),
+    "eps2": (CONST + 7520, [128, 48], BF16),
     "root": (A + 14912, [128, 48], F32),
     "xtg": (A + 20544, [128, 9, 48], F32),
     "ygg": (A + 22272, [128, 9, 48], F32),
~~~

The check likely passes: 48 columns of BF16 are 96 bytes, from CONST+7520 to CONST+7616, where WORK begins. No other entry on CONST reaches these bytes, so the second fold reads what gemma1b's attn_out wrote. Gather 5 and the lifetime of roots appear sound in the lines read.

~~~text
tile_stack_gemma1b_dsv2_olmo1.py: 48 modules, 2081 lines
Relative error of output 0 in the simulator: 5.162e-03
Relative error of output 1 in the simulator: 6.762e-03
Relative error of output 2 in the simulator: 7.605e-03
1 passed
~~~

## Why

The change writes eps2 in gemma1b's attn_out and reads its columns 32 to 47 in the second fold.finish, called at src/schedule.py:166. With eps2 at A+14816, those columns lay at A+14880 to A+14912, inside dsv2's lv and xgb. src/dsv2/keys.py:11 writes lv and src/dsv2/attn_out.py:31 writes xgb, both before that read. The failing run named gemma_eps2 as read and dsv2_xgb as conflicting; it does not isolate lv's part. Moving eps2 alone to CONST+7520 made the run pass.

In these runs, a value carried from gemma1b's attn_out to the second fold failed on bytes that another tile's write took in between, and held in CONST: x1b in the source before and in the version that passed, and eps2 in the latter.

Read before the verdict: src/schedule.py:40-118, src/gemma1b/plan.py:1-80, src/schedule.py:113-175, src/dsv2/plan.py:1-75, src/dsv2/attn_out.py:1-60, src/gemma1b/fold.py:1-50, src/common/order.py:85-164, src/common/exchange.py:1-60, src/common/stream.py:1-60.
